# Will this change to a Trainium2 kernel pass its check?

The kernel runs 3 model parts in a row (electra, cnx2, lstm) on the 8 cores of one Trainium2 chip. It is written with Tile and Bass and kept as a source tree under src/, which a build step joins into one file. The check builds it, runs it in the instruction-level simulator with the race detector on, and compares the outputs with a reference. The source before the change passes.

## The change

~~~diff
--- a/src/cnx2/ffn.py
+++ b/src/cnx2/ffn.py
@@ -11,7 +11,7 @@
     for k in range(KT if b == 0 else 0):
         heat(env, s.take((k // 2, k % 2)), 1)
     ps = [s.take(bank)[:, PAD:PAD + POS] for bank in UP]
-    heat(env, a.banks[3][:, 0, :], 0 if b == 0 else 3)
+    heat(env, a.banks[3][:, 0, :], 3 if b == 0 else 8)
     hall = [a[f"c_hall{h}"][:].rearrange("p r (k t) -> p r k t", k=HK) for h in range(2)]
     def part(m, h):
         for i in range(HK):
--- a/src/cnx2/finish.py
+++ b/src/cnx2/finish.py
@@ -20,7 +20,7 @@
     nc, a, dve, x = env.nc, env.arena, s.dve, env.arena["c_x"]
     s.need(nc.vector, "c_x'")
     marks, parts = [], []
-    heat(env, s.take((3, 0)), 8)
+    heat(env, s.take((3, 0)), 9)
     for h in range(2):
         bank = s.take((3, h))
         s.need(nc.tensor, f"c_recv{h}")
--- a/src/cnx2/layer.py
+++ b/src/cnx2/layer.py
@@ -5,7 +5,7 @@
 from src.electra import leave
 Act = mybir.ActivationFunctionType
 def run(env, s, loads):
-    h_mail, y_mail, out_mail = ([Mail(env, f"c_{n}{h}") for h in range(2)] for n in ("h", "y", "o"))
+    h_mail, y_mail = ([Mail(env, f"c_{n}{h}") for h in range(2)] for n in "hy")
     z_mail = Mail(env, "c_z")
     def load(n, mail):
         env.stream.issue(s, [loads.pop(0) for _ in range(min(n, len(loads)))], gate=(mail.arrived, mail.arrived.n))
@@ -19,7 +19,7 @@
         prepare.fold_up(env, s, b)
         if b == 0:
             prepare.diagonals(env, s, 1, 0, 2)
-        load(11, h_mail[1])
+        load(9, h_mail[1])
         if b == 0:
             s.need(env.nc.gpsimd, "c_hall1")
             leave.share(env, s)
@@ -27,7 +27,7 @@
         if b == 0:
             tables.warm(env, s, Act.Sqrt)
         response.share(env, s, b, z_mail)
-        load(6, z_mail)
+        load(5, z_mail)
         if b == 0:
             prepare.diagonals(env, s, 1, 2, 4)
         response.scale(env, s)
@@ -35,13 +35,12 @@
         if b == 0:
             prepare.diagonals(env, s, 1, 4, 7)
         finish.add(env, s, b == 1)
-        load(11 if b == 0 else 7, y_mail[1])
+        load(11 if b == 0 else 0, y_mail[1])
     for h in range(2):
         s.need(env.nc.gpsimd, f"c_y1{h}")
-        m = out_mail[h].send(env, env.arena["y1all"][:, h, :, :], env.arena["c_y1"][:, h, :], "repeat", "R p f -> S p R f")
-        s.note(f"y1all{h}", (out_mail[h].arrived, m))
-        h_mail[h].close(s, [f"c_hall{h}"], [f"c_h{h}"])
+        m = h_mail[h].send(env, env.arena["y1all"][:, h, :, :], env.arena["c_y1"][:, h, :], "repeat", "R p f -> S p R f")
+        s.note(f"y1all{h}", (h_mail[h].arrived, m))
+        h_mail[h].close(s, [f"c_hall{h}", "y1all"], [f"c_h{h}", "c_y1"])
         y_mail[h].close(s, ["c_recv"], ["c_send"])
-        out_mail[h].close(s, ["y1all"], ["c_y1"])
     z_mail.close(s, ["c_sizes"], ["c_size"])
 
--- a/src/cnx2/prepare.py
+++ b/src/cnx2/prepare.py
@@ -20,7 +20,7 @@
     env.stream.hold(nc.tensor, f"c_wup{b}")
     s.need(nc.tensor, f"c_colb{b}")
     fold.bias(env, s, w, KT, MT, a[f"c_colb{b}"][:, COL["b"]:COL["b"] + KT], col[:, COL["b_up"]:COL["b_up"] + MT], a[f"c_bup{b}"][:], (3, 1))
-    m = fold.gain(env, s, w, col[:, COL["g"]:COL["g"] + KT], range(KT), s.dve)
+    m = fold.gain(env, s, w, col[:, COL["g"]:COL["g"] + KT], range(KT))
     s.note(f"c_wup{b}", (s.dve, m))
     s.done(s.pe, s.pe.n, f"c_colb{b}")
     s.done(s.dve, m, f"c_wup{b}", f"c_bup{b}", f"c_col{b}")
--- a/src/cnx2/response.py
+++ b/src/cnx2/response.py
@@ -14,7 +14,7 @@
     nc, a, pe, act, dve = env.nc, env.arena, s.pe, s.act, s.dve
     bank, den, sc, hid = s.take((3, 1)), a["c_den"], a["c_scale"], a["c_hid"]
     dve.hold(nc.tensor, dve.n)
-    heat(env, bank, 6)
+    heat(env, bank, 11)
     s.need(nc.tensor, "c_sizes")
     m = pe(nc.tensor.matmul(bank[:, 0:24], lhsT=a["mean32"][:], rhs=a["c_sizes"][:].rearrange("p r m -> p (r m)"), start=True, stop=True))
     pe.hold(nc.vector, m)
--- a/src/common/fold.py
+++ b/src/common/fold.py
@@ -9,9 +9,8 @@
     m = s.dve(nc.vector.tensor_tensor(out=out, in0=ps[:, 0:mt], in1=b_up, op=Op.add))
     s.give(bank, s.dve, m)
     return m
-def gain(env, s, w, col, ks, line):
-    eng = env.nc.gpsimd if line is s.pool else env.nc.vector
+def gain(env, s, w, col, ks):
     for k in ks:
-        m = line(eng.tensor_scalar(out=w[:, k, :], in0=w[:, k, :], scalar1=col[:, k:k + 1], scalar2=None, op0=Op.mult))
+        m = s.dve(env.nc.vector.tensor_scalar_mul(w[:, k, :], w[:, k, :], col[:, k:k + 1]))
     return m
 
--- a/src/lstm/layer.py
+++ b/src/lstm/layer.py
@@ -1,5 +1,6 @@
 from concourse import mybir
 from src.common import tables
+from src.common.exchange import Mail
 from src.common.heat import heat
 from src.lstm import prepare, rows
 from src.lstm.config import GROUP, SLOTS, STEPS
@@ -13,9 +14,11 @@
 TAIL = ["heat 4", "2.project", "2.share_x", "1.up2", "1.down", "heat 6", "2.stats", "x 1.share_parts", "2.turn", "2.up", "1.total", "1.share_out", "2.down",
         "2.share_parts", "heat 8", "2.total", "2.share_out"]
 SENDS = ("share_x", "share_parts", "share_out")
-LOADS = (4, 3, 2, 1, 1, 1)
+LOADS = (4, 5, 2, 2, 1, 1, 1)
 def run(env, s, loads):
-    posts, rec = [Post(env, s, g) for g in range(3)], Recurrence(env, s)
+    mails = {n: Mail(env, f"l_{n}") for n in ("x", "p0", "p1", "o0", "o1", "o2")}
+    posts, rec = [Post(env, s, g, mails["x"], mails[f"p{g % 2}"], mails[f"o{g}"]) for g in range(3)], Recurrence(env, s)
+    env.stream.issue(s, [loads.pop(0) for _ in range(8)], gate=s.board["y1all1"][0])
     rows.gather(env, s)
     for i in range(STEPS):
         step(env, s, rec, posts, i)
@@ -64,7 +67,7 @@
     if i + 1 < STEPS:
         rec.gates_x(i + 1, range(8, SLOTS))
     if i + 1 < STEPS:
-        heat(env, s.take((3, 0)), 6 if i < 4 or i == 5 else 2)
+        heat(env, s.take((3, 0)), 4 if i < 4 or i == 5 else 1)
     for name in names:
         if name.split(".")[1] not in SENDS:
             stage(posts, name)
@@ -72,8 +75,8 @@
         rows.turn(env, s, i)
     if i in (1, 2, 7):
         posts[{1: 0, 2: 1, 7: 2}[i]].residual()
-    if i == 3:
+    if i == 4:
         prepare.mlp_bias(env, s)
-    if i in (3, 4, 5, 6):
-        prepare.mlp_gain(env, s, range(3 * (i - 3), 3 * (i - 2)))
+    if i in (4, 5, 6):
+        prepare.mlp_gain(env, s, range(4 * (i - 4), 4 * (i - 3)))
 
--- a/src/lstm/post.py
+++ b/src/lstm/post.py
@@ -1,14 +1,13 @@
 from concourse import bass, mybir
 from concourse.alu_op_type import AluOpType as Op
 from src.common import norm
-from src.common.exchange import Mail
 from src.common.heat import transpose
 from src.lstm.config import BATCH, EPS, H, ROWS, SLOTS, UNITS, weight_slot
 Act = mybir.ActivationFunctionType
 class Post:
-    def __init__(self, env, s, g):
+    def __init__(self, env, s, g, x_mail, p_mail, o_mail):
         self.env, self.s, self.g, self.a, self.nc = env, s, g, env.arena, env.nc
-        self.x_mail, self.p_mail, self.o_mail = (Mail(env, f"l_{n}{g}") for n in ("x", "p", "o"))
+        self.x_mail, self.p_mail, self.o_mail = x_mail, p_mail, o_mail
     def note(self, key, line, m):
         self.s.note(f"{key}{self.g}", (line, m))
     def need(self, engine, *keys):
--- a/src/lstm/prepare.py
+++ b/src/lstm/prepare.py
@@ -28,9 +28,8 @@
     m = fold.bias(env, s, a["l_wmup"], SLOTS, 3, a["l_colb"][:, 12:24], col[:, 24:27], a["l_bmup"][:], (3, 1))
     s.note("l_bmup", (s.dve, m))
     s.done(s.pe, s.pe.n, "l_colb")
-    s.dve.hold(nc.gpsimd, m)
 def mlp_gain(env, s, ks):
-    m = fold.gain(env, s, env.arena["l_wmup"], env.arena["l_col"], ks, s.pool)
-    s.note("l_wmup", (s.pool, m))
-    s.done(s.pool, m, "l_wmup", "l_col")
+    m = fold.gain(env, s, env.arena["l_wmup"], env.arena["l_col"], ks)
+    s.note("l_wmup", (s.dve, m))
+    s.done(s.dve, m, "l_wmup", "l_col")
 
--- a/src/lstm/recur.py
+++ b/src/lstm/recur.py
@@ -1,7 +1,7 @@
 from concourse import mybir
 from concourse.alu_op_type import AluOpType as Op
+from src.common.arena import BF16
 from src.common.exchange import Mail
-from src.common.heat import transpose
 from src.lstm.config import BATCH, CT, SLOTS, V, weight_slot
 Act = mybir.ActivationFunctionType
 G = 4 * V
@@ -49,9 +49,9 @@
         self.updated[i] = s.dve(nc.vector.tensor_tensor(out=a["l_h"][:], in0=o, in1=a["l_tc"][:], op=Op.mult))
     def share(self, i):
         env, s, nc, a = self.env, self.s, self.env.nc, self.env.arena
-        pt, hs, mail = s.take((1, i % 2))[0:V, 0:128], a["l_hs"][:, i % 2, :], self.mails[i % 2]
+        pt, hs, mail = s.take((1, i % 2)).bitcast(BF16)[0:V, 0:128], a["l_hs"][:, i % 2, :], self.mails[i % 2]
         s.dve.hold(nc.tensor, self.updated[i])
-        m = s.pe(transpose(env, pt, a["l_h"][:], a["ident"][:]))
+        m = s.pe(nc.tensor.transpose(pt, a["l_h"][:], a["ident"][:]))
         s.pe.hold(nc.vector, m)
         mail.sent.hold(nc.vector, mail.sent.n)
         m = s.dve(nc.vector.tensor_copy(out=hs, in_=pt))
--- a/src/schedule.py
+++ b/src/schedule.py
@@ -26,14 +26,14 @@
     attend.run(env, s)
     rows.between(env, s, lloads.w_back(env, "pool")[0:12])
     wide, thin = lloads.w_in(env), lloads.w_back(env)[12:]
-    issue(s, down[1:] + cloads.weights(env, 0) + cloads.weights(env, 1) + wide[0:5], gate=s.board["e_mixR"][0])
+    issue(s, down[1:] + cloads.weights(env, 0) + cloads.weights(env, 1) + wide[0:5] + lloads.initial(env), gate=s.board["e_mixR"][0])
     marks = rows.mix_out(env, s)
     hid = ffn.up(env, s, marks)
     cprep.cols(env, s, 1, (2, 0))
     prepare.initial(env, s, (2, 1))
     cprep.diagonals(env, s, 0, 3, 7)
     leave.turn(env, s, ffn.down(env, s, hid))
-    return [*thin[0:5], wide[5], *thin[5:16], *thin[16:21], wide[6], *thin[21:31], wide[7], *thin[31:]] + lloads.initial(env) + lloads.mlp_small(env) + lloads.mlp(env)
+    return [*thin[0:5], wide[5], *thin[5:16], *thin[16:21], wide[6], *thin[21:31], wide[7], *thin[31:]] + lloads.mlp_small(env) + lloads.mlp(env)
 def run(env):
     place(env.arena)
     constants.identity(env)
~~~

## Review

The diff makes the three Post objects in src/lstm/layer.py share the mail l_x, and groups 0 and 2 share l_p0, while each Post formerly built its own mails in src/lstm/post.py. Which methods of Post send and wait on x_mail, and with which marks?

~~~text
$ cat -n src/lstm/post.py | sed -n '1,80p'
1	from concourse import bass, mybir
2	from concourse.alu_op_type import AluOpType as Op
3	from src.common import norm
4	from src.common.exchange import Mail
5	from src.common.heat import transpose
6	from src.lstm.config import BATCH, EPS, H, ROWS, SLOTS, UNITS, weight_slot
7	Act = mybir.ActivationFunctionType
8	class Post:
9	    def __init__(self, env, s, g):
10	        self.env, self.s, self.g, self.a, self.nc = env, s, g, env.arena, env.nc
11	        self.x_mail, self.p_mail, self.o_mail = (Mail(env, f"l_{n}{g}") for n in ("x", "p", "o"))
12	    def note(self, key, line, m):
13	        self.s.note(f"{key}{self.g}", (line, m))
14	    def need(self, engine, *keys):
15	        self.s.need(engine, *(f"{key}{self.g}" for key in keys))
16	    def sent_before(self, key, engine):
17	        if self.g:
18	            self.s.need(engine, f"{key}{self.g - 1}")
19	    def keep(self, step):
20	        a, i = self.a, step % 4
21	        if i == 0 and self.g:
22	            self.s.need(self.nc.vector, f"l_tr_read{self.g - 1}")
23	        src = a["l_hT"][:, step + 1, :].rearrange("p (c b) -> p c b", b=BATCH)
24	        self.note("kept", self.s.dve, self.s.dve(self.nc.vector.tensor_copy(out=a["l_tr"][:, :, BATCH * i:BATCH * i + BATCH], in_=src)))
25	        self.s.done(self.s.dve, self.s.dve.n, "l_tr", "l_hT")
26	    def residual(self):
27	        a, g = self.a, self.g
28	        src = a["l_y1r"][:, g, bass.ds(self.env.pid["pool"] % 4 * UNITS, UNITS)]
29	        self.s.need(self.nc.gpsimd, f"l_y1r{g}")
30	        self.env.stream.hold(self.nc.gpsimd, "l_bo")
31	        if g == 2:
32	            self.s.need(self.nc.gpsimd, "x_sent0")
33	        self.note("xres", self.s.pool, self.s.pool(self.nc.gpsimd.tensor_tensor(out=a["l_xres"][:, g % 2, :], in0=src, in1=a["l_bo"][:], op=Op.add)))
34	        self.s.done(self.s.pool, self.s.pool.n, "l_y1r", "l_bo", "l_xres")
35	    def project(self):
36	        a, nc, s, g = self.a, self.nc, self.s, self.g
37	        ps, xo = s.take((2, 0))[:, 0:UNITS], a["l_xo"][:, g, :]
38	        self.need(nc.tensor, "kept")
39	        self.env.stream.hold(nc.tensor, "l_wo")
40	        for c in range(SLOTS):
41	            mm = nc.tensor.matmul(ps, lhsT=a["l_tr"][:, c, :], rhs=a["l_wo"][:, weight_slot(c), :], start=c == 0, stop=c == SLOTS - 1)
42	        m = s.pe(mm)
43	        s.pe.hold(nc.vector, m)
44	        self.note("l_tr_read", s.pe, m)
45	        self.need(nc.vector, "xres")
46	        x = s.dve(nc.vector.tensor_tensor(out=xo, in0=ps, in1=a["l_xres"][:, g % 2, :], op=Op.add))
47	        s.give((2, 0), s.dve, x)
48	        s.dve.hold(nc.gpsimd, x)
49	        s.dve.hold(nc.vector, x)
50	        self.sent_before("x_sent", nc.gpsimd)
51	        self.sent_before("x_sent", nc.vector)
52	        self.env.stream.hold(nc.gpsimd, "l_bmd")
53	        st = s.dve(nc.vector.bn_stats(out=a["l_st"][:], in_=xo))
54	        c = s.pool(nc.gpsimd.tensor_copy(out=a["l_xs"][:], in_=xo))
55	        s.note(f"xs{g}", (s.pool, c), (s.dve, st))
56	        s.pool.hold(nc.gpsimd, c)
57	        s.dve.hold(nc.gpsimd, st)
58	        self.late = lambda: self.note("xo", s.pool, s.pool(nc.gpsimd.tensor_tensor(out=xo, in0=xo, in1=a["l_bmd"][:], op=Op.add)))
59	        s.done(s.pe, m, "l_tr", "l_wo")
60	        s.done(s.dve, st, "l_xres", "l_xo", "l_st")
61	    def share_x(self):
62	        a, env, mail = self.a, self.env, self.x_mail
63	        self.need(self.nc.gpsimd, "xs")
64	        mail.send(env, a["l_stall"][:, self.g % 2, :, :], a["l_st"][:], "repeat", "R p f -> S p R f")
65	        self.note("xall", mail.arrived, mail.send(env, a["l_xall"][:, self.g % 2, :, :], a["l_xs"][:], "repeat", "R p f -> S p R f"))
66	        self.note("x_sent", mail.sent, mail.sent.n)
67	        self.late()
68	        mail.close(self.s, ["l_xall", "l_stall"], ["l_xs", "l_st"])
69	        self.s.done(self.s.pool, self.s.pool.n, "l_xo", "l_xs", "l_bmd")
70	    def stats(self):
71	        a, nc, s = self.a, self.nc, self.s
72	        self.need(nc.vector, "xall")
73	        m = norm.row_scale(self.env, s, a["l_stall"][:, self.g % 2, :, :].rearrange("p r f -> p (r f)"), 8, a["l_mv"][:, self.g % 2, :], EPS,
74	                           root="act" if self.g == 2 else "pool")
75	        self.note("scale", s.dve if self.g == 2 else s.pool, m)
76	        s.done(s.dve, s.dve.n, "l_stall", "l_mv")
77	        s.done(s.pool, s.pool.n, "l_mv", "half")
78	        s.done(s.act, s.act.n, "l_mv")
79	    def turn(self):
80	        a, nc, s, g = self.a, self.nc, self.s, self.g % 2
~~~

Each Post sends twice in share_x, after its own xs, and waits on mail.arrived in stats; from group 1 on, project also waits for x_sent of the previous group. One shared counter could let a peer's group 1 increments meet a group 0 wait. How do the remaining stages send and wait on p_mail?

~~~text
$ cat -n src/lstm/post.py | sed -n '79,158p'
79	    def turn(self):
80	        a, nc, s, g = self.a, self.nc, self.s, self.g % 2
81	        x, mv = a["l_xall"][:, g, :, :].rearrange("p r f -> p (r f)"), a["l_mv"][:, g, :]
82	        self.need(nc.vector, "scale")
83	        nx, marks, out = a["l_nx"], [], []
84	        for h in range(4):
85	            cols = slice(384 * h, 384 * h + 384)
86	            marks.append(norm.row_normal(self.env, s, nx[:, cols], x[:, cols], mv))
87	        for h in range(4):
88	            ps = s.take((2, h % 2))
89	            s.dve.hold(nc.tensor, marks[h])
90	            for c in range(3):
91	                mm = transpose(self.env, ps[:, 128 * c:128 * c + 128], nx[:, 384 * h + 128 * c:384 * h + 128 * c + 128], a["ident"][:])
92	            m = s.pe(mm)
93	            dst, src = a["l_nT"][:, g, 3 * h:3 * h + 3, :], ps[:, 0:384].rearrange("p (c r) -> p c r", c=3)
94	            if h % 2 == 0:
95	                s.pe.hold(nc.scalar, m)
96	                out.append((s.act, s.act(nc.scalar.activation(dst, src, Act.Copy))))
97	            else:
98	                s.pe.hold(nc.vector, m)
99	                out.append((s.dve, s.dve(nc.vector.tensor_copy(out=dst, in_=src))))
100	            s.give((2, h % 2), *out[h])
101	        s.note(f"nT0_{self.g}", *out[0:2])
102	        s.note(f"nT1_{self.g}", *out[2:4])
103	        s.done(s.pe, s.pe.n, "l_nx", "ident")
104	        s.done(s.act, s.act.n, "l_nT")
105	        s.done(s.dve, s.dve.n, "l_nT", "l_nx", "l_mv", "l_xall")
106	    def up01(self):
107	        self.up(range(0, 2))
108	    def up2(self):
109	        self.up(range(2, 3))
110	    def up(self, ms=range(3)):
111	        a, nc, s = self.a, self.nc, self.s
112	        s.need(nc.tensor, "l_wmup")
113	        s.need(nc.scalar, "l_bmup")
114	        for m in ms:
115	            ps = s.take((3, 0))[:, ROWS * m:ROWS * m + ROWS]
116	            for k in range(SLOTS):
117	                if m == ms[0] and k % 6 == 0:
118	                    s.need(nc.tensor, f"nT{k // 6}_{self.g}")
119	                mm = nc.tensor.matmul(ps, lhsT=a["l_wmup"][:, k, 128 * m:128 * m + 128], rhs=a["l_nT"][:, self.g % 2, k, :], start=k == 0, stop=k == SLOTS - 1)
120	            s.pe.hold(nc.scalar, s.pe(mm))
121	            self.note("hid", s.act, s.act(nc.scalar.activation(a["l_hid"][:, m, :], ps, Act.Relu, bias=a["l_bmup"][:, m:m + 1])))
122	            s.give((3, 0), s.act, s.act.n)
123	        s.done(s.pe, s.pe.n, "l_nT", "l_wmup")
124	        s.done(s.act, s.act.n, "l_hid", "l_bmup")
125	    def down(self, ns=range(3)):
126	        a, nc, s = self.a, self.nc, self.s
127	        self.need(nc.tensor, "hid")
128	        self.env.stream.hold(nc.tensor, "l_wmdown")
129	        for e in (nc.scalar, nc.vector):
130	            self.sent_before("p_sent", e)
131	        for n in ns:
132	            bank = ((3, 1), (2, 0), (2, 1))[n]
133	            ps = s.take(bank)
134	            for m in range(3):
135	                mm = nc.tensor.matmul(ps, lhsT=a["l_hid"][:, m, :], rhs=a["l_wmdown"][:, m, 512 * n:512 * n + 512], start=m == 0, stop=m == 2)
136	            m = s.pe(mm)
137	            out = a["l_psend"][:, 512 * n:512 * n + 512]
138	            if n == 1:
139	                s.pe.hold(nc.scalar, m)
140	                self.note(f"part{n}_", s.act, s.act(nc.scalar.activation(out, ps, Act.Copy)))
141	                s.give(bank, s.act, s.act.n)
142	            else:
143	                s.pe.hold(nc.vector, m)
144	                self.note(f"part{n}_", s.dve, s.dve(nc.vector.tensor_copy(out=out, in_=ps)))
145	                s.give(bank, s.dve, s.dve.n)
146	        s.done(s.pe, s.pe.n, "l_hid", "l_wmdown")
147	        s.done(s.act, s.act.n, "l_psend")
148	        s.done(s.dve, s.dve.n, "l_psend")
149	    def share_parts(self):
150	        for n in range(3):
151	            self.need(self.nc.gpsimd, f"part{n}_")
152	        m = self.p_mail.send(self.env, self.a["l_precv"][:, self.g, :, :], self.a["l_psend"][:], "rearrange", "R p (S f) -> S p R f")
153	        self.note("precv", self.p_mail.arrived, m)
154	        self.s.done(self.p_mail.arrived, m, "l_precv")
155	        self.note("p_sent", self.p_mail.sent, self.p_mail.sent.n)
156	        self.s.done(self.p_mail.sent, self.p_mail.sent.n, "l_psend")
157	    def total(self):
158	        a, nc, s, g = self.a, self.nc, self.s, self.g
~~~

Line 11 of post.py above builds the x, p and o mails of a Post from Mail in src/common/exchange.py. How does Mail count arrivals and sends, and which queue and semaphore does each mail use?

~~~text
$ grep -rnE '.*' src/common/exchange.py
1:from src.common.lines import Line
2:ARRIVED = 16
3:class Mail:
4:    def __init__(self, env, name):
5:        self.arrived = Line(env.tc, f"{name}_in", ARRIVED, fresh=True)
6:        self.sent = Line(env.tc, f"{name}_out", env.nc.gpsimd.remote_dma_broadcast_local_sem_inc)
7:        env.transfers += [self.arrived, self.sent]
8:    def send(self, env, dst, src, kind, pattern, **sizes):
9:        env.nc.gpsimd.remote_dma_broadcast_einops(dst, src, self.arrived.sem, self.sent.sem, sizes=sizes or None, **{kind: pattern})
10:        self.arrived.n += ARRIVED
11:        self.sent.n += self.sent.step
12:        return self.arrived.n
13:    def close(self, s, dst, src):
14:        s.done(self.arrived, self.arrived.n, *dst)
15:        s.done(self.sent, self.sent.n, *src)
16:def hello(env, s):
17:    a, mail = env.arena, Mail(env, "hello")
18:    s.need(env.nc.gpsimd, "half")
19:    mail.send(env, a["hello"][:].rearrange("p (r f) -> p r f", f=1), a["half"][0:1, 0:1], "repeat", "R p f -> S p R f")
20:    mail.close(s, ["hello"], ["half"])
~~~

One send adds 16 to a mail's count, and l_precv has one slot per group. Groups 0, 1 and 2 now share l_x and groups 0 and 2 share l_p0. In which step does src/lstm/layer.py run share_x, stats, share_parts and total of each group, and where do its loads and mlp_gain calls stand?

~~~text
$ cat -n src/lstm/layer.py | sed -n '1,80p'
1	from concourse import mybir
2	from src.common import tables
3	from src.common.heat import heat
4	from src.lstm import prepare, rows
5	from src.lstm.config import GROUP, SLOTS, STEPS
6	from src.lstm.post import Post
7	from src.lstm.recur import Recurrence
8	Act = mybir.ActivationFunctionType
9	PLAN = {
10	    4: ["0.project"], 5: ["0.share_x", "0.stats"], 6: ["0.turn"], 7: ["0.up01"], 8: ["0.up2", "1.project"], 9: ["1.share_x", "0.down", "1.stats"],
11	    10: ["0.share_parts", "1.turn", "0.total"], 11: ["0.share_out", "1.up01"],
12	}
13	TAIL = ["heat 4", "2.project", "2.share_x", "1.up2", "1.down", "heat 6", "2.stats", "x 1.share_parts", "2.turn", "2.up", "1.total", "1.share_out", "2.down",
14	        "2.share_parts", "heat 8", "2.total", "2.share_out"]
15	SENDS = ("share_x", "share_parts", "share_out")
16	LOADS = (4, 3, 2, 1, 1, 1)
17	def run(env, s, loads):
18	    posts, rec = [Post(env, s, g) for g in range(3)], Recurrence(env, s)
19	    rows.gather(env, s)
20	    for i in range(STEPS):
21	        step(env, s, rec, posts, i)
22	        if i < len(LOADS):
23	            env.stream.issue(s, [loads.pop(0) for _ in range(min(LOADS[i], len(loads)))], gate=(rec.mails[i % 2].arrived, rec.arrived[i + 1]))
24	    assert not loads
25	    rec.close()
26	    rec.mails[(STEPS - 1) % 2].arrived.hold(env.nc.vector, rec.arrived[STEPS])
27	    posts[2].keep(STEPS - 1)
28	    tables.warm(env, s, Act.Sqrt)
29	    for name in TAIL:
30	        if name.startswith("heat"):
31	            heat(env, s.take((3, 1)), int(name[5:]))
32	        elif name.startswith("x "):
33	            s.need(env.nc.gpsimd, "xall2")
34	            stage(posts, name[2:])
35	        else:
36	            stage(posts, name)
37	    return posts
38	def stage(posts, name):
39	    g, what = name.split(".")
40	    getattr(posts[int(g)], what)()
41	def step(env, s, rec, posts, i):
42	    nc, names = env.nc, PLAN.get(i, [])
43	    if i == 0:
44	        env.stream.hold(nc.tensor, "l_bin", "l_win", "l_wback")
45	        s.need(nc.tensor, "part", "l_start")
46	        rec.bias(0)
47	        rec.gates_h(0, stop=False)
48	        s.need(nc.tensor, "y1t_first")
49	        rec.ready = s.pe(rec.gates_x(0, stop=True))
50	        s.need(nc.tensor, "y1t")
51	    else:
52	        rec.gates_h(i)
53	        for e in (nc.vector, nc.gpsimd):
54	            rec.mails[(i - 1) % 2].arrived.hold(e, rec.arrived[i])
55	        posts[(i - 1) // GROUP].keep(i - 1)
56	    for name in names:
57	        if name.split(".")[1] in SENDS:
58	            stage(posts, name)
59	    rec.cell(i)
60	    if i + 1 < STEPS:
61	        rec.bias(i + 1)
62	        rec.gates_x(i + 1, range(0, 8))
63	    rec.share(i)
64	    if i + 1 < STEPS:
65	        rec.gates_x(i + 1, range(8, SLOTS))
66	    if i + 1 < STEPS:
67	        heat(env, s.take((3, 0)), 6 if i < 4 or i == 5 else 2)
68	    for name in names:
69	        if name.split(".")[1] not in SENDS:
70	            stage(posts, name)
71	    if i in (0, 1, 2):
72	        rows.turn(env, s, i)
73	    if i in (1, 2, 7):
74	        posts[{1: 0, 2: 1, 7: 2}[i]].residual()
75	    if i == 3:
76	        prepare.mlp_bias(env, s)
77	    if i in (3, 4, 5, 6):
78	        prepare.mlp_gain(env, s, range(3 * (i - 3), 3 * (i - 2)))
~~~

Those lines showed share_x 0 in step 5, share_x 1 in step 9, share_x 2 in the tail, and stats waiting in the same places. In src/cnx2/ffn.py, which the diff changes, who guards bank (3,0) before the new heat of block 0, and where is c_hall awaited?

~~~text
$ cat -n src/cnx2/ffn.py | sed -n '1,60p'
1	from concourse import mybir
2	from concourse.alu_op_type import AluOpType as Op
3	from src.cnx2.config import COL, HK, KT, MT, OWN, PAD, POS, WIN
4	from src.common.heat import heat
5	from src.common.views import windows
6	Act = mybir.ActivationFunctionType
7	UP = ((3, 0), (3, 1), (0, 0))
8	def up(env, s, b):
9	    nc, a, pe, act, dve, pool = env.nc, env.arena, s.pe, s.act, s.dve, s.pool
10	    s.need(nc.tensor, f"c_wup{b}")
11	    for k in range(KT if b == 0 else 0):
12	        heat(env, s.take((k // 2, k % 2)), 1)
13	    ps = [s.take(bank)[:, PAD:PAD + POS] for bank in UP]
14	    heat(env, a.banks[3][:, 0, :], 0 if b == 0 else 3)
15	    hall = [a[f"c_hall{h}"][:].rearrange("p r (k t) -> p r k t", k=HK) for h in range(2)]
16	    def part(m, h):
17	        for i in range(HK):
18	            k = HK * h + i
19	            mm = nc.tensor.matmul(ps[m].rearrange("p (r t) -> p r t", t=OWN), lhsT=a[f"c_wup{b}"][:, k, 128 * m:128 * m + 128],
20	                                  rhs=hall[h][:, :, i, :], start=k == 0, stop=k == KT - 1)
21	        return mm
22	    s.need(nc.tensor, "c_hall0")
23	    part(0, 0)
24	    part(1, 0)
25	    s.need(nc.tensor, "c_hall1")
26	    marks = [pe(part(0, 1)), pe(part(1, 1))]
27	    part(2, 0)
28	    marks.append(pe(part(2, 1)))
29	    for m in range(MT):
30	        pe.hold(nc.scalar, marks[m])
31	        g = act(nc.scalar.activation(a["c_hid"][:, m, :], ps[m], Act.Gelu_apprx_tanh, bias=a[f"c_bup{b}"][:, m:m + 1]))
32	        s.give(UP[m], act, g)
33	        act.hold(nc.vector, g)
34	        q = dve(nc.vector.scalar_tensor_tensor(out=a["c_junk"][:, m, :], in0=a["c_hid"][:, m, :], scalar=1.0, in1=a["c_hid"][:, m, :], op0=Op.mult, op1=Op.mult, accum_out=a["c_ssq"][:, m:m + 1]))
35	        dve.hold(nc.gpsimd, q)
36	        z = pool(nc.gpsimd.tensor_tensor(out=a["c_size"][:, m:m + 1], in0=a["c_ssq"][:, m:m + 1], in1=a["half"][:, 2:3], op=Op.pow))
37	    s.note("c_size", (pool, z))
38	    s.note("c_hid", (act, g))
39	    s.done(pe, pe.n, "c_hall0", "c_hall1", f"c_wup{b}")
40	    s.done(act, g, f"c_bup{b}")
41	    s.done(dve, dve.n, "c_junk", "c_ssq")
42	    s.done(pool, z, "c_ssq")
43	def down(env, s, b, mail):
44	    nc, a, pe, act, dve = env.nc, env.arena, s.pe, s.act, s.dve
45	    ps = [s.take((k // 2, k % 2)) for k in range(KT)]
46	    w, evac, ls = a[f"c_wdown{b}"], [], a[f"c_col{b}"][:, COL["ls"]:COL["ls"] + KT]
47	    env.stream.hold(nc.tensor, f"c_wdown{b}")
48	    s.need(nc.tensor, "c_hid_0")
49	    for k in range(KT):
50	        nc.tensor.matmul(ps[k][:, PAD:PAD + POS], lhsT=w[:, 0, 128 * k:128 * k + 128], rhs=a["c_hid"][:, 0, :], start=True, stop=False)
51	    s.need(nc.tensor, "c_hid_1", "c_hid_2")
52	    for e in (nc.scalar, nc.vector):
53	        mail[0].sent.hold(e, mail[0].sent.n)
54	        mail[1].sent.hold(e, mail[1].sent.n)
55	    for k in range(KT):
56	        for m in (1, 2):
57	            mm = nc.tensor.matmul(ps[k][:, PAD:PAD + POS], lhsT=w[:, m, 128 * k:128 * k + 128], rhs=a["c_hid"][:, m, :], start=False, stop=m == 2)
58	        mark = pe(mm)
59	        src = windows(ps[k], 0, OWN, 8, WIN)
60	        dst = a["c_send"][:, k // HK, :, :].rearrange("p s (k t) -> p s k t", k=HK)[:, :, k % HK, :]
~~~

The diff moves lloads.initial into the batch gated on e_mixR and issues 8 more loads on the y1all1 gate, through env.stream of src/common/stream.py, a name read from the hold calls with the path likely. How does issue gate and hold, and does a batch wait for earlier occupants of its memory?

~~~text
$ cat -n src/common/stream.py | sed -n '1,60p'
1	RING = 12
2	LOADED = 16
3	class Load:
4	    def __init__(self, name, dst, src):
5	        self.name, self.dst, self.src = name, dst, src
6	class Stream:
7	    def __init__(self, env):
8	        self.env, self.at, self.own, self.here = env, 0, 0, {}
9	        self.ring = [env.tc.alloc_semaphore(f"load{i}") for i in range(RING)]
10	    def issue(self, s, loads, queue=None, gate=None):
11	        eng = queue or self.env.nc.sync
12	        if gate and loads:
13	            gate[0].hold(eng, gate[1])
14	        for load in loads:
15	            slot, turn = self.at % RING, self.at // RING
16	            self.at += 1
17	            if turn:
18	                eng.wait_ge(self.ring[slot], LOADED * turn)
19	            self.start(s, eng, load, self.ring[slot], LOADED * (turn + 1))
20	    def issue_pool(self, s, *groups):
21	        for group in groups:
22	            self.own += 1
23	            sem = self.env.tc.alloc_semaphore(f"pload{self.own}")
24	            for load in group:
25	                self.start(s, self.env.nc.gpsimd, load, sem, LOADED * len(group))
26	    def start(self, s, eng, load, sem, count):
27	        eng.dma_start(out=load.dst, in_=load.src).then_inc(sem, LOADED)
28	        self.here.setdefault(load.name, {})[sem.num] = (sem, count)
29	        s.done_at.setdefault((sem, count), []).append(self.env.arena[load.name][:])
30	    def hold(self, engine, *names, first=None):
31	        for name in names:
32	            for sem, count in [*self.here[name].values()][:first]:
33	                engine.wait_ge(sem, count)
~~~

Line 13 of ffn.py takes bank (3,0) before the heat of line 14, so that heat is ordered. Stream.issue itself waits only for its gate and the ring of 12. Which tiles do lloads.initial, mlp_small, mlp, w_in and w_back fill?

~~~text
$ grep -rnE 'initial|Load\(|def (mlp|w_in|w_back|mlp_small)|c_wup|c_wdown|l_wmup|l_wmdown|l_wo"|l_start' src
src/electra/loads.py:8:    return [Load("e_x", a["e_x"][:, 0:2, :], x[:, 0:2, :]), Load("e_x", a["e_x"][:, 2:5, :], x[:, 2:5, :])], [
src/electra/loads.py:9:        Load("e_wqk", a["e_wqk"][:, :, 0:64], kp("q")), Load("e_wqk", a["e_wqk"][:, :, 64:128], kp("k")), Load("e_wv", a["e_wv"][:], kp("v")),
src/electra/loads.py:10:        *[Load("e_bqk", a["e_bqk"][64 * i:64 * i + 64, :], ins[f"electra_b_{n}"].unsqueeze(1)) for i, n in enumerate("qk")],
src/electra/loads.py:11:        Load("e_bv", a["e_bv"][:], ins["electra_b_v"].unsqueeze(1))]
src/electra/loads.py:16:    out = [Load("e_vec", a["e_vec"][:, i, :], ins[f"electra_{n}"].partition_broadcast(KEEP)) for i, n in enumerate(("b_o", "g_a", "b_a", "b_down", "g_m", "b_m"))]
src/electra/loads.py:17:    return out + [Load("e_brow", a["e_brow"][0:1, :], ins["electra_b_up"].unsqueeze(0))]
src/electra/loads.py:21:    return [Load("e_wo", a["e_wo"][:], ins["electra_w_o"].rearrange("(h e) d -> e h d", e=64)),
src/electra/loads.py:22:            *[Load("e_wup", a["e_wup"][:, :, 1024 * h:1024 * h + 1024], up[:, :, 1024 * h:1024 * h + 1024]) for h in range(2)]]
src/electra/loads.py:25:    return [Load("e_res", res[0:WIN - HALO, :], x[bass.ds(pid * B_ROWS + 253, WIN - HALO), :]),
src/electra/loads.py:26:            Load("e_res", res[WIN - HALO:WIN, :], x[bass.ds((pid * B_ROWS + 304) % 640, HALO), :]),
src/electra/loads.py:27:            Load("e_res", res[WIN:KEEP, :], x[bass.ds(pid * A_ROWS, A_ROWS), :])]
src/electra/loads.py:30:    return [Load("e_wdown", a["e_wdown"][:, 8 * h:8 * h + 8, :], down[:, 8 * h:8 * h + 8, :]) for h in range(2)]
src/cnx2/ffn.py:10:    s.need(nc.tensor, f"c_wup{b}")
src/cnx2/ffn.py:19:            mm = nc.tensor.matmul(ps[m].rearrange("p (r t) -> p r t", t=OWN), lhsT=a[f"c_wup{b}"][:, k, 128 * m:128 * m + 128],
src/cnx2/ffn.py:39:    s.done(pe, pe.n, "c_hall0", "c_hall1", f"c_wup{b}")
src/cnx2/ffn.py:46:    w, evac, ls = a[f"c_wdown{b}"], [], a[f"c_col{b}"][:, COL["ls"]:COL["ls"] + KT]
src/cnx2/ffn.py:47:    env.stream.hold(nc.tensor, f"c_wdown{b}")
src/cnx2/ffn.py:74:    s.done(pe, pe.n, f"c_wdown{b}", "c_hid")
src/cnx2/prepare.py:19:    nc, a, col, w = env.nc, env.arena, env.arena[f"c_col{b}"], env.arena[f"c_wup{b}"]
src/cnx2/prepare.py:20:    env.stream.hold(nc.tensor, f"c_wup{b}")
src/cnx2/prepare.py:24:    s.note(f"c_wup{b}", (s.dve, m))
src/cnx2/prepare.py:26:    s.done(s.dve, m, f"c_wup{b}", f"c_bup{b}", f"c_col{b}")
src/cnx2/loads.py:9:    return [Load(f"c_wup{b}", a[f"c_wup{b}"][:], ins[f"cnx2_w_up{b}"].rearrange("(k p) c -> p k c", p=128)),
src/cnx2/loads.py:10:            Load(f"c_wdown{b}", a[f"c_wdown{b}"][:], ins[f"cnx2_w_down{b}"].rearrange("(m p) c -> p m c", p=128))]
src/schedule.py:33:    prepare.initial(env, s, (2, 1))
src/schedule.py:36:    return [*thin[0:5], wide[5], *thin[5:16], *thin[16:21], wide[6], *thin[21:31], wide[7], *thin[31:]] + lloads.initial(env) + lloads.mlp_small(env) + lloads.mlp(env)
src/common/columns.py:7:        out.append(Load(stage, env.arena[stage][row:row + n, :], v.rearrange("(n c) -> n c", c=128)))
src/lstm/layer.py:45:        s.need(nc.tensor, "part", "l_start")
src/lstm/plan.py:4:MLP = [("l_wmup", (128, SLOTS, MID), BF16), ("l_wmdown", (128, 3, H), BF16), ("l_wo", (128, SLOTS, UNITS), BF16)]
src/lstm/prepare.py:4:def initial(env, s, bank):
src/lstm/prepare.py:20:    s.note("l_start", (s.dve, last))
src/lstm/prepare.py:23:def mlp_bias(env, s):
src/lstm/prepare.py:26:    env.stream.hold(nc.tensor, "l_wmup")
src/lstm/prepare.py:28:    m = fold.bias(env, s, a["l_wmup"], SLOTS, 3, a["l_colb"][:, 12:24], col[:, 24:27], a["l_bmup"][:], (3, 1))
src/lstm/prepare.py:32:def mlp_gain(env, s, ks):
src/lstm/prepare.py:33:    m = fold.gain(env, s, env.arena["l_wmup"], env.arena["l_col"], ks, s.pool)
src/lstm/prepare.py:34:    s.note("l_wmup", (s.pool, m))
src/lstm/prepare.py:35:    s.done(s.pool, m, "l_wmup", "l_col")
src/lstm/post.py:39:        self.env.stream.hold(nc.tensor, "l_wo")
src/lstm/post.py:41:            mm = nc.tensor.matmul(ps, lhsT=a["l_tr"][:, c, :], rhs=a["l_wo"][:, weight_slot(c), :], start=c == 0, stop=c == SLOTS - 1)
(61 lines in all)
~~~

place(env.arena) is named in the context lines of src/schedule.py. What does src/common/arena.py, named in the diff by its BF16 import, say about placement?

~~~text
$ grep -rnE '.*' src/common/arena.py
1:from concourse import mybir
2:BF16, F32 = mybir.dt.bfloat16, mybir.dt.float32
3:SIZE = {BF16: 2, F32: 4}
4:TOTAL = 212736
5:def nbytes(shape, dtype):
6:    n = SIZE[dtype]
7:    for s in shape[1:]:
8:        n *= s
9:    return -(-n // 32) * 32
10:class Arena:
11:    def __init__(self, nc):
12:        self.nc = nc
13:        self.base = -(-nc.sbuf_base // 64) * 64
14:        nc.alloc_sbuf_tensor("arena", [128, TOTAL], mybir.dt.uint8)
15:        self.at = {}
16:        self.banks = [nc.alloc_psum_tensor(f"pair{i}", [128, 2, 512], F32) for i in range(4)]
17:    def stack(self, start, plan):
18:        for name, shape, dtype in plan:
19:            t = self.nc.alloc_sbuf_tensor_at(name, list(shape), dtype, offset=self.base + start)
20:            self.at[name] = t
21:            start += nbytes(shape, dtype)
22:        assert start <= TOTAL, (plan[-1][0], start)
23:        return start
24:    def __getitem__(self, name):
25:        return self.at[name]
26:    def pair_of(self, ap):
27:        return next(b for b in self.banks if b.name == ap.tensor.name)[:]
~~~

Line 4 of src/lstm/plan.py lists l_wmup, l_wmdown and l_wo, and Arena.stack in arena.py places a plan's tiles at computed offsets without any wait. The grep printed no definition of these lloads functions. Which destinations and how many loads do initial, mlp_small, mlp, w_in and w_back give, the path src/lstm/loads.py being likely?

~~~text
$ cat -n src/lstm/loads.py | sed -n '1,60p'
1	from concourse import bass
2	from src.common import columns
3	from src.common.stream import Load
4	from src.lstm.config import BATCH, CT, SLOTS, UNITS, V
5	def state(env):
6	    a, ins, u0 = env.arena, env.ins, env.pid["pool"] * UNITS
7	    return [Load("l_h0", a["l_h0"][:], ins["lstm_h0"]),
8	            *[Load("l_c0", a["l_c0"][BATCH * j:BATCH * j + BATCH, :], ins["lstm_c0"][:, bass.ds(u0 + V * j, V)]) for j in range(CT)]]
9	def initial(env):
10	    a, b_in = env.arena, env.ins["lstm_b_in"].rearrange("(g u) -> g u", g=4)[:, bass.ds(env.pid["sp"] * UNITS, UNITS)]
11	    return [Load("l_bin", a["l_bin"][:], b_in.partition_broadcast(128))]
12	def w_in(env):
13	    src = env.ins["lstm_w_in"].rearrange("(k p) (g u) -> p k g u", p=128, g=4)[:, :, :, bass.ds(env.pid["sp"] * UNITS, UNITS)]
14	    return [Load("l_win", env.arena["l_win"][:, 6 * h:6 * h + 6, g, :], src[:, 6 * h:6 * h + 6, g, :]) for g in range(4) for h in range(2)]
15	def w_back(env, queue="sp"):
16	    src = env.ins["lstm_w_back"].rearrange("(r s q) (g u) -> s g r q u", r=8, s=SLOTS, q=16, g=4)[:, :, :, :, bass.ds(env.pid[queue] * UNITS, UNITS)]
17	    return [Load("l_wback", env.arena["l_wback"][:, s, g, :], src[s, g]) for s in range(SLOTS) for g in range(4)]
18	def mlp_small(env):
19	    a, ins = env.arena, env.ins
20	    out = columns.loads(env, "l_stage", [ins[f"lstm_{n}"] for n in ("g_m", "b_m", "b_mup")])
21	    out += [Load("l_bo", a["l_bo"][:], ins["lstm_b_o"].partition_broadcast(128)), Load("l_bmd", a["l_bmd"][:], ins["lstm_b_mdown"].partition_broadcast(128))]
22	    return out
23	def mlp(env):
24	    a, ins = env.arena, env.ins
25	    wo = ins["lstm_w_o"].rearrange("(r s q) c -> s r q c", r=8, s=SLOTS, q=16)
26	    out = [Load("l_wo", a["l_wo"][:, s, :], wo[s]) for s in range(SLOTS)]
27	    up = ins["lstm_w_mup"].rearrange("(k p) c -> p k c", p=128)
28	    out += [Load("l_wmup", a["l_wmup"][:, 3 * h:3 * h + 3, :], up[:, 3 * h:3 * h + 3, :]) for h in range(4)]
29	    down = ins["lstm_w_mdown"].rearrange("(m p) c -> p m c", p=128)
30	    return out + [Load("l_wmdown", a["l_wmdown"][:, m, :], down[:, m, :]) for m in range(3)]
~~~

The counts close: 39 wide and thin, 5 small (columns likely 3) and 19 mlp loads make 63, and the new issues take 39, 8 and 16. Each l_wmup load precedes mlp_bias. Only l_bin moves earlier. Where is l_bin placed, over which older tiles, and what dtype has l_h?

~~~text
$ grep -rnE 'stack\(|, (BF16|F32)\)|def transpose|tensor\.transpose|bitcast|first=[0-9a-z]' src
src/electra/plan.py:4:    ("e_wqk", (128, 4, 128), BF16), ("e_wv", (128, 4, 64), BF16), ("e_wo", (64, HEADS, D), BF16),
src/electra/plan.py:5:    ("e_wup", (128, 4, 2048), BF16), ("e_wdown", (128, 16, D), BF16),
src/electra/plan.py:6:    ("e_brow", (128, 2048), BF16),
src/electra/plan.py:9:    ("e_bqk", (128, 1), BF16), ("e_bqk32", (128, 1), F32), ("e_bv", (64, 1), BF16), ("e_bv32", (64, 1), F32),
src/electra/plan.py:10:    ("e_vec", (KEEP, 6, D), BF16),
src/electra/plan.py:11:    ("e_res", (KEEP, D), BF16), ("e_stage", (16, 128), BF16), ("col_a", (128, 16), F32),
src/electra/plan.py:14:    ("e_mixT", (64, 648), BF16), ("e_mixR", (64, HEADS, KEEP), BF16), ("e_x1", (KEEP, D), F32), ("e_bias", (KEEP, D), F32), ("e_mv", (KEEP, 8), F32),
src/electra/plan.py:17:    ("e_x", (128, 5, D), BF16), ("e_xT", (128, 4, 640), BF16), ("e_qT", (64, 640), BF16), ("e_kT", (64, 640), BF16),
src/electra/plan.py:18:    ("e_v", (128, 5, E), BF16), ("e_p", (128, 2, 640), BF16), ("e_pT", (128, 2, 5, 128), BF16), ("e_max", (128, 8), F32), ("e_sum", (128, 8), F32),
src/electra/plan.py:21:    ("e_t", (KEEP, D), F32), ("e_stats", (KEEP, 24), F32), ("e_nx", (KEEP, D), BF16),
src/electra/plan.py:22:    ("e_nT", (128, 4, KEEP), BF16), ("e_hid", (128, 16, KEEP), BF16),
src/electra/plan.py:24:KEPT = [("e_y0", (KEEP, D), BF16), ("e_y0all", (KEEP, HEADS, D), BF16)]
src/electra/attend.py:46:            mm = nc.tensor.transpose(ps.bitcast(BF16)[:, 128 * k:128 * k + 128], p[:, 128 * k:128 * k + 128], ident[:])
src/electra/attend.py:51:        copied[n] = act(nc.scalar.activation(pt, ps.bitcast(BF16)[:, 0:640].rearrange("p (k c) -> p k c", k=TILES), Act.Copy))
src/electra/qkv.py:11:        hold(nc.tensor, "e_x", first=1 if t < 2 else None)
src/cnx2/plan.py:3:WEIGHTS = [(f"c_{n}{b}", s, BF16) for b in range(2) for n, s in (
src/cnx2/plan.py:6:    ("stage", (COLS, 128), BF16), ("col", (128, COLS), F32), ("colb", (128, COLS), BF16), ("bup", (128, MT), F32), ("lsb", (128, KT), F32))]
src/cnx2/plan.py:7:SHARED = [("c_xb", (128, KT, WIN), BF16)]
src/cnx2/plan.py:9:    ("c_x", (128, KT, WIN), F32), ("c_u", (128, KT, OWN), BF16), ("c_sq", (128, KT, OWN), BF16), ("c_c", (128, KT, OWN), F32),
src/cnx2/plan.py:10:    ("c_mean", (128, OWN), F32), ("c_std", (128, OWN), F32), ("c_rstd", (128, OWN), F32),
src/cnx2/plan.py:11:    ("c_h0", (128, HK * OWN), BF16), ("c_h1", (128, HK * OWN), BF16), ("c_hid", (128, MT, POS), BF16), ("c_junk", (128, MT, POS), BF16),
src/cnx2/plan.py:12:    ("c_ssq", (128, 4), F32), ("c_size", (128, 3), F32), ("c_sizes", (128, 8, 3), F32), ("c_gs", (128, 4), F32), ("c_den", (128, 4), F32),
src/cnx2/plan.py:13:    ("c_scale", (128, 4), F32), ("c_junk2", (128, 24), F32),
src/cnx2/plan.py:14:    ("c_send", (128, 2, 8, HK * WIN), BF16), ("c_recv", (128, 2, 8, HK * WIN), BF16),
src/cnx2/plan.py:16:MAIL = [("c_hall0", (128, 8, HK * OWN), BF16), ("c_hall1", (128, 8, HK * OWN), BF16)]
src/cnx2/plan.py:17:KEPT = [("c_y1", (128, 2, HK * OWN), BF16), ("y1all", (128, 2, 8, HK * OWN), BF16), ("y1t", (128, KT, POS), BF16)]
src/common/arena.py:16:        self.banks = [nc.alloc_psum_tensor(f"pair{i}", [128, 2, 512], F32) for i in range(4)]
src/common/arena.py:17:    def stack(self, start, plan):
src/common/constants.py:5:    ("ident", (128, 128), BF16), ("ones", (128, 128), BF16), ("mean32", (128, 128), F32), ("part", (128, 32), BF16), ("heat", (128, 512), BF16),
src/common/constants.py:6:    ("half", (128, 4), F32), ("eps5", (128, 1), F32), ("eps6", (128, 1), F32), ("edge", (128, 2), F32), ("edges", (128, 9), F32), ("warm", (1, 32), F32), ("hello", (1, 8), F32),
src/common/columns.py:12:    ps = s.take(bank).bitcast(BF16)[:, 0:rows]
src/common/columns.py:14:    m = s.pe(nc.tensor.transpose(ps, a[stage][0:rows, :], a["ident"][0:rows, 0:rows]))
src/common/heat.py:6:def transpose(env, out, src, ident):
src/common/map.py:6:    small = a.stack(0, constants.PLAN + cnx2.CONSTS + cnx2.SHARED + lstm.CONSTS)
src/common/map.py:7:    weights = a.stack(small, electra.WEIGHTS)
src/common/map.py:8:    assert a.stack(small, lstm.MLP + lstm.POST_ROWS) <= weights
src/common/map.py:9:    kept = a.stack(weights, electra.KEPT + cnx2.MAIL + cnx2.KEPT)
src/common/map.py:10:    state = a.stack(kept, lstm.STATE)
src/common/map.py:11:    bridge = a.stack(state, electra.CONSTS + electra.BRIDGE)
src/common/map.py:12:    work = max(a.stack(bridge, electra.FRONT), a.stack(bridge, electra.BACK), a.stack(state, cnx2.WORK))
(57 lines in all)
~~~

map.py stacks lstm.MLP and POST_ROWS over electra.WEIGHTS, and attend.py line 46 already transposes BF16 into a bitcast PSUM bank, but no l_h or l_bin row appeared. In which lstm plan list do l_bin and l_h stand with what dtype, which engines wait for precv, and is tensor_scalar_mul used in src/lstm?

~~~text
$ grep -rnE '\("l_|"precv|o_mail|"o_sent|l_bin|tensor_scalar_mul|^(CONSTS|STATE|POST_ROWS|KEPT|RUN|WORK|[A-Z_]+) = (\[|lstm)|l_precv|e_wdown"' src/lstm
src/lstm/recur.py:24:        return self.gates(i, lambda c: a["part"][:], lambda c: a["l_bin"][:], [0], start=True)
src/lstm/recur.py:64:        s.done(s.pe, s.pe.n, "l_hT", "l_wback", "l_win", "y1t", "l_bin", "part", "l_h")
src/lstm/layer.py:13:TAIL = ["heat 4", "2.project", "2.share_x", "1.up2", "1.down", "heat 6", "2.stats", "x 1.share_parts", "2.turn", "2.up", "1.total", "1.share_out", "2.down",
src/lstm/layer.py:44:        env.stream.hold(nc.tensor, "l_bin", "l_win", "l_wback")
src/lstm/plan.py:3:RECUR = [("l_win", (128, SLOTS, 4, UNITS), BF16), ("l_wback", (128, SLOTS, 4, UNITS), BF16)]
src/lstm/plan.py:4:MLP = [("l_wmup", (128, SLOTS, MID), BF16), ("l_wmdown", (128, 3, H), BF16), ("l_wo", (128, SLOTS, UNITS), BF16)]
src/lstm/plan.py:5:CONSTS = [
src/lstm/plan.py:6:    ("l_bin", (128, 4, UNITS), BF16), ("l_bo", (128, UNITS), BF16), ("l_bmd", (128, UNITS), BF16), ("l_stage", (27, 128), BF16),
src/lstm/plan.py:7:    ("l_col", (128, 27), F32), ("l_colb", (128, 27), BF16), ("l_bmup", (128, 3), F32),
src/lstm/plan.py:9:STATE = [
src/lstm/plan.py:10:    ("l_h0", (BATCH, H), BF16), ("l_h0p", (BATCH, H), BF16), ("l_c0", (128, V), BF16), ("l_hT", (128, STEPS + 1, SLOTS * BATCH), BF16),
src/lstm/plan.py:11:    ("l_if", (128, 2, 2 * V), F32), ("l_o", (128, 2, V), F32), ("l_gc", (128, 2 * V), F32), ("l_m", (128, 2 * V), F32), ("l_tc", (128, V), F32),
src/lstm/plan.py:12:    ("l_h", (128, V), BF16), ("l_hs", (V, 2, 128), BF16),
src/lstm/plan.py:14:POST_ROWS = [
src/lstm/plan.py:15:    ("l_y1r", (128, 3, 768), BF16), ("l_tr", (128, SLOTS, ROWS), BF16), ("l_xall", (128, 2, 8, UNITS), BF16), ("l_nT", (128, 2, SLOTS, ROWS), BF16),
src/lstm/plan.py:17:POST = [
src/lstm/plan.py:18:    ("l_xres", (128, 2, UNITS), F32), ("l_xo", (128, 3, UNITS), F32), ("l_xs", (128, UNITS), BF16),
src/lstm/plan.py:19:    ("l_st", (128, 6), F32), ("l_stall", (128, 2, 8, 6), F32), ("l_mv", (128, 2, 8), F32), ("l_nx", (128, H), BF16),
src/lstm/plan.py:20:    ("l_hid", (128, 3, ROWS), BF16), ("l_psend", (128, H), BF16), ("l_precv", (128, 3, 8, UNITS), BF16),
src/lstm/plan.py:21:    ("l_own", (128, UNITS), BF16), *[(f"l_out{g}", (128, 8, UNITS), BF16) for g in range(3)],
src/lstm/prepare.py:20:    s.note("l_start", (s.dve, last))
src/lstm/prepare.py:29:    s.note("l_bmup", (s.dve, m))
src/lstm/prepare.py:34:    s.note("l_wmup", (s.pool, m))
src/lstm/post.py:11:        self.x_mail, self.p_mail, self.o_mail = (Mail(env, f"l_{n}{g}") for n in ("x", "p", "o"))
src/lstm/post.py:44:        self.note("l_tr_read", s.pe, m)
src/lstm/post.py:152:        m = self.p_mail.send(self.env, self.a["l_precv"][:, self.g, :, :], self.a["l_psend"][:], "rearrange", "R p (S f) -> S p R f")
src/lstm/post.py:153:        self.note("precv", self.p_mail.arrived, m)
src/lstm/post.py:154:        self.s.done(self.p_mail.arrived, m, "l_precv")
src/lstm/post.py:160:        self.need(nc.tensor, "precv")
src/lstm/post.py:162:            mm = nc.tensor.matmul(ps, lhsT=a["ident"][:], rhs=a["l_precv"][:, g, r, :], start=r == 0, stop=r == 7)
src/lstm/post.py:166:        self.sent_before("o_sent", nc.vector)
src/lstm/post.py:169:        s.done(s.pe, m, "l_precv", "ident")
src/lstm/post.py:173:        m = self.o_mail.send(self.env, self.a[f"l_out{self.g}"][:], self.a["l_own"][:], "repeat", "R p f -> S p R f")
src/lstm/post.py:174:        self.note("out", self.o_mail.arrived, m)
src/lstm/post.py:175:        self.s.done(self.o_mail.arrived, m, f"l_out{self.g}")
src/lstm/post.py:176:        self.note("o_sent", self.o_mail.sent, self.o_mail.sent.n)
src/lstm/post.py:177:        self.s.done(self.o_mail.sent, self.o_mail.sent.n, "l_own")
src/lstm/loads.py:7:    return [Load("l_h0", a["l_h0"][:], ins["lstm_h0"]),
src/lstm/loads.py:8:            *[Load("l_c0", a["l_c0"][BATCH * j:BATCH * j + BATCH, :], ins["lstm_c0"][:, bass.ds(u0 + V * j, V)]) for j in range(CT)]]
src/lstm/loads.py:11:    return [Load("l_bin", a["l_bin"][:], b_in.partition_broadcast(128))]
(46 lines in all)
~~~

l_bin lies in lstm.CONSTS, which map.py stacks apart from other regions; l_h is BF16; the tensor engine alone takes the precv wait, at post.py line 160; tensor_scalar_mul was not found in src/lstm. Does the library define tensor_scalar_mul and transpose with these arguments?

~~~text
$ grep -rnE 'def tensor_scalar_mul|def transpose|[Ss]emaphore race|sem_race|race.*semaphore|ambiguous' lib/concourse
(library or docs, not printed)
~~~

The stub lib/concourse/bass_primitives_rust.pyi defines tensor_scalar_mul at lines 546 and 833 and transpose at lines 648 and 732; of these four only the transpose at line 648 showed its arguments, and the detector's rule was not shown, so both stay open, as does src/common/lines.py. The counts and orders that were read hold. Does the changed kernel pass the check?

## Verdict

1. Change: y1 travels on the c_h mails, three Posts share l_x, groups 0 and 2 share l_p0, loads move, the l_wmup gain goes to the vector engine, and share transposes in BF16.
2. Before, separate mails kept the counts apart. Now l_x needs order: stats 0 waits on the vector engine in step 5, and share_x 1 comes in step 9, after holds on the later recurrence exchanges (layer.py 53-54). Stats 1 (step 9) likewise precedes share_x 2 in the tail. Precv 0 is awaited by the tensor engine in step 10 (post.py 160), before 2.project.
3. For c_h, the tensor engine awaits both halls (ffn.py 22-25) before down's parts go out; a peer's y1 likely needs those parts from all cores. The sync gates on c_h1 also wait, with rising counts.
4. Loads: 39 + 5 + 19 = 63; issued 9+5+11+9+5 = 39, then 8, then 4+5+2+2+1+1+1 = 16. The l_wmup loads are issued by step 3, before mlp_bias in step 4. Only l_bin moves earlier, and map.py stacks CONSTS apart.
5. The heat in ffn.py follows the take of bank (3,0). l_h is BF16, and attend.py 46 transposes the same way.
6. Weightiest risk: a semaphore race on the shared mails. The order in 2 and 3 closes it, but the detector's rule, Line and finish.py were not read and stay open. Passing is likely.

Forecast: passes.

## The check

~~~text
tile_stack_electra_cnx2_lstm.py: 40 modules, 1542 lines
Relative error of output 0 in the simulator: 4.167e-03
Relative error of output 1 in the simulator: 5.174e-03
Relative error of output 2 in the simulator: 6.084e-03
1 passed
~~~

## What the pass rests on

The changed kernel passed all three comparisons, so the shared counts held. Groups 0 and 2 share l_p0, while layer.py's TAIL lists 1.share_parts, 1.total and 2.share_parts close together. exchange.py line 1 imports Line from src/common/lines.py: how does it hold a count?

~~~text
$ cat -n src/common/lines.py | sed -n '1,60p'
1	from contextlib import contextmanager
2	class Line:
3	    def __init__(self, tc, name, step=1, fresh=False):
4	        self.sem, self.step, self.n, self.name = tc.alloc_semaphore(name, fresh=fresh), step, 0, name
5	    def __call__(self, inst):
6	        inst.then_inc(self.sem, self.step)
7	        self.n += self.step
8	        return self.n
9	    def hold(self, engine, mark):
10	        engine.wait_ge(self.sem, mark)
11	class Section:
12	    def __init__(self, env, done):
13	        self.env, self.done_at, self.board, self.credit = env, done, {}, {}
14	        self.pe, self.act, self.dve, self.pool = env.lines
15	    def done(self, line, mark, *names):
16	        whole = [self.env.arena[n][:] if isinstance(n, str) else self.env.arena.pair_of(n) for n in names]
17	        self.done_at.setdefault((line.sem, mark), []).extend(whole)
18	    def close_lines(self):
19	        for line in (*self.env.lines, *self.env.transfers):
20	            if line.n:
21	                self.done_at.setdefault((line.sem, line.n), [])
22	    def note(self, name, *marks):
23	        self.board[name] = marks
24	    def need(self, engine, *names):
25	        for name in names:
26	            for line, mark in self.board[name]:
27	                line.hold(engine, mark)
28	    def meet(self, *engines):
29	        for engine in engines:
30	            for line in self.env.lines:
31	                line.hold(engine, line.n)
32	    def give(self, bank, line, mark):
33	        self.credit[bank] = (line, mark)
34	    def take(self, bank):
35	        if bank in self.credit:
36	            line, mark = self.credit.pop(bank)
37	            line.hold(self.env.nc.tensor, mark)
38	        return self.env.arena.banks[bank[0]][:, bank[1], :]
39	@contextmanager
40	def section(env, name):
41	    done = {}
42	    with env.tc.tile_critical(name=name, done=done):
43	        sec = Section(env, done)
44	        yield sec
45	        sec.close_lines()
~~~

lines.py leaves the detector's own rule open. The earlier grep pointed to lib/concourse/kernels/custom_comms/integration.py line 438, on signals that the race detector rejects.

~~~text
$ cat -n lib/concourse/kernels/custom_comms/integration.py | sed -n '425,450p'
(library or docs, not printed)
~~~

Two points in src/lstm/post.py remain for the p mails: total waits for precv (line 160 in the source before the change), and share_out follows it. Does total or share_out of group 1 make any engine wait for peers in a way that would order group 2's parts after every core's precv wait?

~~~text
$ cat -n src/lstm/post.py | sed -n '145,182p'
145	        s.done(s.pe, s.pe.n, "l_hid", "l_wmdown")
146	        s.done(s.act, s.act.n, "l_psend")
147	        s.done(s.dve, s.dve.n, "l_psend")
148	    def share_parts(self):
149	        for n in range(3):
150	            self.need(self.nc.gpsimd, f"part{n}_")
151	        m = self.p_mail.send(self.env, self.a["l_precv"][:, self.g, :, :], self.a["l_psend"][:], "rearrange", "R p (S f) -> S p R f")
152	        self.note("precv", self.p_mail.arrived, m)
153	        self.s.done(self.p_mail.arrived, m, "l_precv")
154	        self.note("p_sent", self.p_mail.sent, self.p_mail.sent.n)
155	        self.s.done(self.p_mail.sent, self.p_mail.sent.n, "l_psend")
156	    def total(self):
157	        a, nc, s, g = self.a, self.nc, self.s, self.g
158	        ps = s.take((3, 0))[:, 0:UNITS]
159	        self.need(nc.tensor, "precv")
160	        for r in range(8):
161	            mm = nc.tensor.matmul(ps, lhsT=a["ident"][:], rhs=a["l_precv"][:, g, r, :], start=r == 0, stop=r == 7)
162	        m = s.pe(mm)
163	        s.pe.hold(nc.vector, m)
164	        self.need(nc.vector, "xo")
165	        self.sent_before("o_sent", nc.vector)
166	        self.note("own", s.dve, s.dve(nc.vector.tensor_tensor(out=a["l_own"][:], in0=ps, in1=a["l_xo"][:, g, :], op=Op.add)))
167	        s.give((3, 0), s.dve, s.dve.n)
168	        s.done(s.pe, m, "l_precv", "ident")
169	        s.done(s.dve, s.dve.n, "l_own", "l_xo")
170	    def share_out(self):
171	        self.need(self.nc.gpsimd, "own")
172	        m = self.o_mail.send(self.env, self.a[f"l_out{self.g}"][:], self.a["l_own"][:], "repeat", "R p f -> S p R f")
173	        self.note("out", self.o_mail.arrived, m)
174	        self.s.done(self.o_mail.arrived, m, f"l_out{self.g}")
175	        self.note("o_sent", self.o_mail.sent, self.o_mail.sent.n)
176	        self.s.done(self.o_mail.sent, self.o_mail.sent.n, "l_own")
177	    def store(self):
178	        g = self.g
179	        self.nc.sync.dma_start(out=self.env.outs[2][ROWS * g:ROWS * g + ROWS, :], in_=self.a[f"l_out{g}"][:].rearrange("p r f -> p (r f)"))
~~~

Those lines gave no such order: total takes the precv wait on the tensor engine and o_sent is a local count, so group 2's parts do not wait for the other cores' precv wait of group 1. Does the check reject groups 1 and 2 on one p mail?

The choice g % 2 keeps groups 1 and 2 on different p mails. Groups 0 and 2 may share one, because the exchange of x of group 2 orders every core's precv wait of group 0 before any group 2 parts. Between share_parts 1 and share_parts 2 a core waits for no answer from the other cores (share_out 1 is sent, but not awaited there): it goes on once its own copies of the parts have arrived. With min(g, 1), its group 2 increment can thus meet another core's wait for group 1, so the race detector should report a SemaphoreRace on l_p1_in.

~~~diff
--- a/src/lstm/layer.py
+++ b/src/lstm/layer.py
@@ -17,7 +17,7 @@
 LOADS = (4, 5, 2, 2, 1, 1, 1)
 def run(env, s, loads):
     mails = {n: Mail(env, f"l_{n}") for n in ("x", "p0", "p1", "o0", "o1", "o2")}
-    posts, rec = [Post(env, s, g, mails["x"], mails[f"p{g % 2}"], mails[f"o{g}"]) for g in range(3)], Recurrence(env, s)
+    posts, rec = [Post(env, s, g, mails["x"], mails[f"p{min(g, 1)}"], mails[f"o{g}"]) for g in range(3)], Recurrence(env, s)
     env.stream.issue(s, [loads.pop(0) for _ in range(8)], gate=s.board["y1all1"][0])
     rows.gather(env, s)
     for i in range(STEPS):
~~~

The build should succeed and the run should be ended by a SemaphoreRace on the semaphore l_p1_in, likely raised between a group 2 parts increment and the group 1 wait or increments of another core.

~~~text
tile_stack_electra_cnx2_lstm.py: 40 modules, 1542 lines
E   concourse.bass_interp.WorkerRaceCondition: Worker process crashed during simulation: 1 (exit code 1), 2 (exit code 1), 3 (exit code 1), 4 (exit code 1), 5 (exit code 1), 6 (exit code 1), 7 (exit code 1), 8 (exit code 1)
E   Worker 1 raised bass_rust.SemaphoreRace: core 6 (I-3929) increments semaphore 143:l_p1_in from 18 to 20 and is ordered neither after PE (I-3889)'s wait for it >= 16 nor after core 3 (I-3802) (incremented it to 2), core 6 (I-3802) (incremented it to 4), core 0 (I-3802) (incremented it to 6), core 1 (I-3802) (incremented it to 8), core 4 (I-3802) (incremented it to 10), core 2 (I-3802) (incremented it to 12), core 5 (I-3802) (incremented it to 14), core 7 (I-3802) (incremented it to 16), which that wait counted: on hardware it may land first and be what that wait saw instead.
E   (The other workers' errors are in this exception's `raised`, and on stderr.)
1 failed
~~~

## Why

In the changed src/lstm/layer.py, groups 0 and 2 share mail l_p0 and group 1 has l_p1. The tensor engine takes group 0's precv wait in step 10, before 2.project and so before 2.share_x; group 2's parts follow 2.stats, which waits for xall2 from all cores. Every core's precv wait of group 0 thus precedes any parts of group 2. With groups 1 and 2 on l_p1, the run ended in a SemaphoreRace: core 6's increment from 18 to 20 was ordered neither after PE's wait for 16 nor after the increments it counted. The runs do not isolate which exchange protects l_p0, nor test the other moves apart.

In these runs, two groups on one p mail held where an awaited all-core exchange separated the first group's precv wait from the second's parts, and failed where 1.share_out between them was sent but not awaited.

Read before the verdict: src/lstm/post.py:1-80, src/lstm/post.py:79-158, src/lstm/layer.py:1-80, src/cnx2/ffn.py:1-60, src/common/stream.py:1-60, src/lstm/loads.py:1-60.
